# Will this change to a Trainium2 kernel pass its check?

The kernel runs 3 model parts in a row (siglip, confl, internlm) on the 8 cores of one Trainium2 chip. It is written with Tile and Bass and kept as a source tree under src/, which a build step joins into one file. The check builds it, runs it in the instruction-level simulator with the race detector on, and compares the outputs with a reference. The source before the change passes.

## The change

~~~diff
--- a/src/common/attention.py
+++ b/src/common/attention.py
@@ -24,18 +24,18 @@
     v.drain()
     v.tensor_scalar(P, P, sm[:, 2:3], None, ALU.mult).then_inc(s.at_p, 1)
 def turn(nc, a, s, n, i):
-    t, P, ps = nc.tensor, a["P"][:, i % 3, :], a.b16(5 + i % 2, 512)
+    t, P, ps = nc.tensor, a["P"][:, i % 3, :], a.f32(5 + i % 2)
     t.wait_ge(s.at_p, n + i + 1)
     if n + i > 1:
         t.wait_ge(s.at_c, n + i - 1)
     for c in range(4):
-        x = t.transpose(ps[:, c * 128 : c * 128 + 128], P[:, c * 128 : c * 128 + 128], a["ident"][:, :])
+        x = t.matmul(ps[:, c * 128 : c * 128 + 128], P[:, c * 128 : c * 128 + 128], a["ident"][:, :], start=True, stop=True, skip_group_check=True)
     x.then_inc(s.at_t, 1)
 def keep(nc, a, s, n, i):
     nc.scalar.wait_ge(s.at_t, n + i + 1)
     if n + i > 1:
         nc.scalar.wait_ge(s.at_v, n + i - 1)
-    nc.scalar.copy(a["PT"][:, i % 2, :], a.b16(5 + i % 2, 512)).then_inc(s.at_c, 1)
+    nc.scalar.copy(a["PT"][:, i % 2, :], a.f32(5 + i % 2)).then_inc(s.at_c, 1)
 def region(a, i, dh, rows):
     lo = rows * (i % 2)
     return a.bank[PV[i // 4][i % 2]][lo : lo + dh, 0:256]
--- a/src/common/consts.py
+++ b/src/common/consts.py
@@ -7,8 +7,6 @@
     p.memset(ident[:, :], 1.0)
     p.drain()
     p.affine_select(ident[:, :], ident[:, :], [[-1, 128]], ALU.is_equal, 0.0, base=0, channel_multiplier=1).then_inc(s.con_pool, 1)
-    v.memset(a["rowS"][:, :], 0.0).then_inc(s.con_rows, 1)
-    v.memset(a["rowC"][:, :], 0.0).then_inc(s.con_rows, 1)
     for i, value in enumerate((0.0, 1e-06, 0.0, 1e-05)):
         v.memset(a["eps"][:, i : i + 1], value)
     v.memset(sel[:, :, :], 0.0)
--- a/src/common/plan.py
+++ b/src/common/plan.py
@@ -14,7 +14,7 @@
 def tables():
     yield chain(0, 2176, ("ident", [128, 128], BF), ("sel", [128, 2, 32], BF), ("gsum", [128, 128], F), ("selg", [4, 128], BF), ("perm", [128, 128], BF),
                 ("fold", [128, 32], F), ("ident32", [128, 128], F), ("eps", [128, 4], F))
-    yield chain(2176, 11072, ("colS", [128, 48], BF), ("colC", [128, 96], BF), ("rowS", [128, 128], BF), ("rowC", [128, 128], BF), ("vecS", [128, 64], F), ("vecC", [128, 128], F),
+    yield chain(2176, 11072, ("colS", [128, 18], BF), ("vecS", [128, 64], F), ("vecC", [128, 128], F),
                 ("brow", [4, 8, 288], BF), ("gout", [128, 2, 256], F), ("qkvb", [128, 6], F))
     yield chain(11072, 22528, ("xown", [128, 2, 288], F), ("xn0", [128, 288], BF), ("xn1", [128, 288], BF), ("tmp0", [128, 288], F), ("tmp1", [128, 288], F),
                 ("xt0", [128, 288], BF), ("xt1", [128, 288], BF), ("hsend0", [128, 288], BF), ("hsend1", [128, 288], BF), ("st", [128, 2, 6], F),
@@ -39,4 +39,6 @@
                 ("cw_pw1", [128, 2, 8, 128], BF), ("cw_pw2", [128, 1, 1024], BF), ("cw_f2up", [128, 8, 512], BF), ("cw_f2down", [128, 4, 1024], BF))
     yield chain(128480, 144864, ("iw_qkv", [128, 16, 512], BF))
     yield chain(175584, SLAB, ("kTc", [128, 128, 128], BF), ("ics", [128, 2, 64], BF))
+    yield chain(175584, SLAB, ("rowC", [1, 14336], BF))
+    yield chain(144864, 175584, ("rowS", [1, 5632], BF))
 
--- a/src/common/sems.py
+++ b/src/common/sems.py
@@ -1,6 +1,6 @@
 LOCAL = """up_pe up_act dn_pe dn_act dn_dve
 at_s at_m at_e at_p at_t at_c at_v at_x
-con_pool con_dve con_rows fin fin1 fin2 res_in vec_in2 n1_dve n1_pe n1_evd n1_act qk_pe qk_dve qk_act v_pe v_act v_dve res_pe res_act
+con_pool con_dve col_act fin fin1 fin2 res_in vec_in2 n1_dve n1_pe n1_evd n1_act qk_pe qk_dve qk_act v_pe v_act v_dve res_pe res_act
 vec_in cst_dve cst_pool vec_pe vec_dve rot_pe rot_dve rot_act tab_pe tab_dve
 glu_pe glu_act glu_dve cv_pe cv_dve cv_tr cv_act
 sent kt_pe kt_act il_pe il_dve il_act fold_dve il_fold fold_pe fold_w hand_pe y_dve""".split()
--- a/src/common/vectors.py
+++ b/src/common/vectors.py
@@ -3,32 +3,34 @@
 ALU = mybir.AluOpType
 class Vectors:
     def __init__(self):
-        self.width, self.nrows, self.col, self.loads, self.rows = 0, 0, {}, [], {}
-    def columns(self, name, ap, parts=128):
-        k = ap.shape[0] // parts
-        self.col[name] = self.width
-        self.loads.append((False, slice(0, parts), slice(self.width, self.width + k), ap.rearrange("(p k) -> p k", p=parts)))
-        self.width += k
-    def row(self, name, ap):
-        n, w = ap.shape
-        self.rows[name] = self.nrows
-        self.loads.append((True, slice(self.nrows, self.nrows + n), slice(0, w), ap))
-        self.nrows += n
-    def close(self):
-        self.col |= {n: self.width + r for n, r in self.rows.items()}
-def load(eng, vec, cols, rows, sem):
-    for turned, p, f, ap in vec.loads:
-        eng.dma_start(out=(rows if turned else cols)[p, f], in_=ap).then_inc(sem, 16)
-def finish(nc, a, vec, cols, rows, out, bank, loaded, pe, dve, gains=()):
-    v, ps, n, w = nc.vector, a.b16(bank, 128), vec.nrows, vec.width
-    nc.tensor.wait_ge(*loaded)
-    nc.tensor.transpose(ps[:, 0:n], rows[0:n, :], a["ident"][0:n, 0:n]).then_inc(pe[0], 1)
-    v.wait_ge(*loaded)
-    v.tensor_copy(out[:, 0:w], cols[:, 0:w])
-    v.wait_ge(pe[0], pe[1] + 1)
-    x = v.tensor_copy(out[:, w : w + n], ps[:, 0:n])
+        self.n, self.w, self.col, self.loads, self.cuts = 0, 0, {}, [], []
+    def add(self, name, ap, k=1, blocks=1):
+        n = ap.shape[0]
+        self.col[name] = self.w
+        self.loads.append((self.n, n, ap))
+        for b in range(blocks):
+            m = n // blocks
+            for c in range(k):
+                self.cuts.append((self.w, self.n + b * m + c, m // k, k))
+                self.w += 1
+        self.n += n
+def load(eng, vec, row, sem):
+    for lo, n, ap in vec.loads:
+        eng.dma_start(out=row[:, lo : lo + n], in_=ap.rearrange("(r n) -> r n", r=1)).then_inc(sem, 16)
+def columns(nc, a, vec, row, bank, loaded, sem, part=slice(None)):
+    t, one = nc.tensor, a["ident"][0:1, 0:1]
+    if not part.start:
+        t.matmul(a.f32(bank, vec.w), a["ident"][:, :], a["sel"][:, 0, 16:17].broadcast_to([128, vec.w]), start=True, stop=True, skip_group_check=True)
+    t.wait_ge(*loaded)
+    for w, lo, n, k in vec.cuts[part]:
+        x = t.matmul(a.f32(bank)[0:n, w : w + 1], row[:, lo : lo + (n - 1) * k + 1 : k], one, start=True, stop=True, skip_group_check=True)
+    x.then_inc(sem, 1)
+def keep(nc, a, vec, bank, out, ready, sem, gains=()):
+    v = nc.vector
+    v.wait_ge(*ready)
+    x = v.tensor_copy(out[:, 0 : vec.w], a.f32(bank, vec.w))
     v.drain()
     for lo, hi in gains:
         x = v.tensor_scalar(out[:, lo:hi], out[:, lo:hi], FACTOR, None, ALU.mult)
-    x.then_inc(dve[0], 1)
+    x.then_inc(sem, 1)
 
--- a/src/confl/plan.py
+++ b/src/confl/plan.py
@@ -4,13 +4,15 @@
 GAINS = ("g_f1", "g_a", "g_c", "g_f2")
 def vectors(vec, ins, pid):
     g = lambda n: ins[f"confl_{n}"]
-    for n in GAINS + ("b_f1", "b_a", "b_c", "b_f2", "b_f1up", "b_f2up"):
-        vec.columns(n, g(n))
+    for n in GAINS + ("b_f1", "b_a", "b_c", "b_f2"):
+        vec.add(n, g(n), 8)
+    for n in ("b_f1up", "b_f2up"):
+        vec.add(n, g(n), 4)
     for n in ("b_q", "b_k", "b_v", "g_dw", "b_dw"):
-        vec.row(n, g(n).rearrange("(h e) -> h e", h=1))
+        vec.add(n, g(n))
     for i, n in enumerate(("b_u", "b_gate")):
-        vec.row(n, g("b_pw1")[bass.ds(pid * 128 + 1024 * i, 128)].rearrange("(h e) -> h e", h=1))
-    vec.row("taps", g("taps"))
+        vec.add(n, g("b_pw1")[bass.ds(pid * 128 + 1024 * i, 128)])
+    vec.add("taps", g("taps").rearrange("j c -> (j c)"), 1, 15)
 def rows(w, k):
     return w.rearrange("(p c) n -> p c n", c=k)
 def load(nc, a, stream, ins, pid):
@@ -23,7 +25,7 @@
         put(WQ + i, a["cw_qkv"][:, i, :, :], rows(g(f"w_{n}"), 8))
     put(WO, a["cw_o"][:, :, :], rows(g("w_o"), 1))
     for i, n in enumerate(("cos", "sin")):
-        put(COS + i, a["cs"][:, i, :, :], g(n).rearrange("(t p) e -> p t e", p=128))
+        put(COS + i, a["cs"][:, i, :, :], g(n).rearrange("(p t) e -> p t e", t=4))
     row("b_f1down")
     row("b_o")
     for i in range(2):
--- a/src/confl/tables.py
+++ b/src/confl/tables.py
@@ -31,8 +31,8 @@
         x = t.matmul(a.f32(4)[:, i * 256 : i * 256 + 256], a["selg"][:, :], a["brow"][:, 6 + i, 0:256], start=True, stop=True, skip_group_check=True)
     x.then_inc(s.tab_pe, 1)
     v.wait_ge(s.tab_pe, 2)
-    v.tensor_copy(a["cosT"][:, :], a.b16(7)[:, 0:512])
-    v.tensor_copy(a["sinT"][:, :], a.b16(7)[:, 512:1024])
+    for i, dst in enumerate((a["cosT"], a["sinT"])):
+        v.tensor_copy(dst[:, :].rearrange("e (p t) -> e t p", t=4), a.b16(7)[:, 512 * i : 512 * i + 512].rearrange("e (t p) -> e t p", t=4))
     v.tensor_scalar(a["gout"][:, 0, :], a.f32(4, 256), FACTOR, None, ALU.mult)
     v.tensor_copy(a["gout"][:, 1, :], a.f32(4)[:, 256:512]).then_inc(s.tab_dve, 1)
 
--- a/src/internlm/keys.py
+++ b/src/internlm/keys.py
@@ -7,9 +7,9 @@
         ps, n = a.b16(banks[i]), 2 * c + i
         if n > 1:
             t.wait_ge(s.kt_act, n - 1)
-        for b in range(GROUP):
-            x = t.transpose(ps[:, b * 128 : b * 128 + 128], a["kTc"][:, GROUP * n + b, :], a["ident"][:, :])
+        for i_s in range(GROUP):
+            x = t.transpose(ps[:, i_s * 128 : i_s * 128 + 128], a["kTc"][:, GROUP * n + i_s, :], a["ident"][:, :])
         x.then_inc(s.kt_pe, 1)
         nc.scalar.wait_ge(s.kt_pe, n + 1)
-        nc.scalar.copy(a["kTc"][:, GROUP * n : GROUP * n + GROUP, :].rearrange("p b s -> p (b s)"), ps).then_inc(s.kt_act, 1)
+        nc.scalar.copy(a["kTc"][:, GROUP * n : GROUP * n + GROUP, :].rearrange("p s b -> p (s b)"), ps).then_inc(s.kt_act, 1)
 
--- a/src/internlm/plan.py
+++ b/src/internlm/plan.py
@@ -1,14 +1,13 @@
 KEYS = 32
-VALS = KEYS + 8
-W = VALS + 2
-VALS2 = W + 6
-WO, ICOS, ISIN = range(VALS2 + 2, VALS2 + 5)
+W = KEYS + 8
+VALS = W + 6
+WO, ICOS, ISIN = range(W + 8, W + 11)
+VALS2 = W + 11
 KB, VB = 16, 32
 def vectors(vec, ins):
-    for i in range(2):
-        vec.columns(f"ilm_g{i}", ins["internlm_g_a"][1024 * i : 1024 * i + 1024])
+    vec.add("ilm_g", ins["internlm_g_a"], 8, 2)
 def keys(nc, a, stream, ins):
-    src = ins["internlm_k_past"].rearrange("b k s e -> s (b k) e")
+    src = ins["internlm_k_past"].rearrange("b k s e -> b (k s) e")
     for c in range(8):
         stream.load(nc.sync, KEYS + c, a["kTc"][:, KB * c : KB * c + KB, :], src[:, KB * c : KB * c + KB, :])
 def values(nc, a, stream, ins, part):
--- a/src/internlm/scores.py
+++ b/src/internlm/scores.py
@@ -9,7 +9,7 @@
     t.wait_ge(s.il_dve, 4)
     t.wait_ge(s.kt_act, 16)
     for b in range(B):
-        x = t.matmul(out[:, b, :], a["kTc"][:, b, :], a["qI"][:, b, :], start=b == 0, stop=b == B - 1, skip_group_check=True)
+        x = t.matmul(out[:, b, :], a["kTc"][:, :, b], a["qI"][:, b, :], start=b == 0, stop=b == B - 1, skip_group_check=True)
     x.then_inc(s.il_pe, 1)
     nc.scalar.wait_ge(s.il_pe, 4)
     nc.scalar.copy(a["sT"][:, :], ps).then_inc(s.il_act, 1)
--- a/src/schedule.py
+++ b/src/schedule.py
@@ -19,55 +19,56 @@
 LATER = "y2 mixI y1_0 hI it1 it2 rot vN snew qb qI sT im isum iP iPb idiag iPT".split()
 def prologue(nc, a, s, stream, ins, vs, vc):
     splan.vectors(vs, ins)
+    vectors.load(nc.gpsimd, vs, a["rowS"], s.vec_in)
     splan.load(nc, a, stream, ins)
-    nc.scalar.wait_ge(s.con_rows, 1)
-    vectors.load(nc.scalar, vs, a["colS"], a["rowS"], s.vec_in)
     consts.make(nc, a, s)
     pid = nc.sync.partition_id()
     entry.residual_load(nc, a, s, ins, pid)
     splan.load_rest(nc, a, stream, ins)
     cplan.vectors(vc, ins, pid)
     iplan.vectors(vc, ins)
-    vc.close()
+    vectors.load(nc.sync, vc, a["rowC"], s.vec_in2)
+    nc.sync.wait_ge(s.vec_dve, 1)
     cplan.load(nc, a, stream, ins, pid)
-    nc.sync.wait_ge(s.con_rows, 2)
-    vectors.load(nc.sync, vc, a["colC"], a["rowC"], s.vec_in2)
+    nc.sync.wait_ge(s.vec_pe, 3)
     iplan.keys(nc, a, stream, ins)
     nc.tensor.wait_ge(s.con_dve, 1)
-    warm(nc, a, 20, 4)
+    vectors.columns(nc, a, vs, a["rowS"], 7, (s.vec_in, 16 * len(vs.loads)), s.vec_pe, slice(0, 18))
+    nc.scalar.wait_ge(s.vec_pe, 1)
+    nc.scalar.copy(a["colS"][:, :], a.f32(7, 18)).then_inc(s.col_act, 1)
+    nc.tensor.wait_ge(s.col_act, 1)
+    vectors.columns(nc, a, vs, a["rowS"], 7, (s.vec_in, 16 * len(vs.loads)), s.vec_pe, slice(18, None))
+    vectors.columns(nc, a, vc, a["rowC"], 3, (s.vec_in2, 16 * len(vc.loads)), s.vec_pe)
 def later_loads(nc, a, s, stream, ins):
-    nc.sync.wait_ge(s.v_pe, 4)
-    iplan.values(nc, a, stream, ins, 0)
     nc.sync.wait_ge(s.gat[1], 48)
     iplan.weights(nc, a, stream, ins)
+    iplan.values(nc, a, stream, ins, 0)
+    iplan.last(nc, a, stream, ins)
+    nc.sync.wait_ge(s.gat[1], 96)
     iplan.values(nc, a, stream, ins, 1)
-    iplan.last(nc, a, stream, ins)
 def blocks(nc, a, s, stream, vs, vc, full):
     S, C = (lambda n: a["vecS"][:, vs.col[n] :]), (lambda n: a["vecC"][:, vc.col[n] :])
     C1 = lambda n: C(n)[:, 0:1]
-    raw = lambda n: a["colS"][:, vs.col[n] : vs.col[n] + 9]
     key = lambda c: keys.chunk(nc, a, s, stream, c, (4, 7))
     got = lambda h, k, row, factor: chain.collect(nc, a, s, h, k, cplan.ROW[row][1], factor, stream.at(cplan.ROW[row][0]))
     take = lambda h: chain.handover(nc, a, s, h, 1, 288, stream.at(splan.BD))
     go = lambda h, k, n: chain.settle(nc, a, s, h, k, C(f"g_{n}"), C(f"b_{n}"))
-    loaded, g = (s.vec_in, 16 * len(vs.loads)), vs.col["g_m"]
+    g = vs.col["g_m"]
+    gains = [(vc.col[n], vc.col[n] + w) for n, w in (("g_f1", 32), ("ilm_g", 16), ("g_dw", 1))]
     def finish():
-        vectors.finish(nc, a, vs, a["colS"], a["rowS"], a["vecS"], 7, loaded, (s.vec_pe, 0), (s.vec_dve, 0), ((g, g + 9),))
-        nc.scalar.wait_ge(s.vec_dve, 1)
-        nc.vector.wait_ge(s.vec_dve, 1)
-        nc.tensor.wait_ge(s.vec_dve, 1)
-    siglip.start(nc, a, s, stream, loaded, raw("b_a"), raw("g_a"), S("b_q"), finish)
+        vectors.keep(nc, a, vs, 7, a["vecS"], (s.vec_pe, 2), s.vec_dve, ((g, g + 9),))
+        vectors.keep(nc, a, vc, 3, a["vecC"], (s.vec_pe, 3), s.vec_dve, gains)
+        nc.scalar.wait_ge(s.vec_dve, 2)
+        nc.tensor.wait_ge(s.vec_dve, 2)
+    siglip.start(nc, a, s, stream, S("b_q"), finish)
     siglip.mixes(nc, a, s, stream, S("g_m"), S("b_m"))
     nc.tensor.wait_ge(s.at_x, 4)
     key(0)
     up_bias = a["vecS"][:, vs.col["b_up"] : vs.col["b_up"] + 4], S("b_up_t")
     siglip.up(nc, a, s, stream, 0, up_bias)
-    gains = [(vc.col[n], vc.col[n] + 8) for n in cplan.GAINS + ("ilm_g0", "ilm_g1")] + [(vc.col["g_dw"], vc.col["g_dw"] + 1)]
     nc.tensor.wait_ge(s.kt_act, 2)
-    vectors.finish(nc, a, vc, a["colC"], a["rowC"], a["vecC"], 4, (s.vec_in2, 16 * len(vc.loads)), (s.vec_pe, 1), (s.vec_dve, 1), gains)
     tables.expand(nc, a, s, stream, C("taps"))
     siglip.down(nc, a, s, stream, 0)
-    nc.tensor.wait_ge(s.vec_dve, 2)
     tables.turn(nc, a, s, stream)
     siglip.up(nc, a, s, stream, 1, up_bias)
     take(0)
@@ -100,9 +101,9 @@
     for h in range(2):
         conv.glu(nc, a, s, stream, h, 4, C1)
     nc.tensor.wait_ge(s.kt_act, 6)
-    iqkv.fold(nc, a, s, stream, C("ilm_g0"), 0)
+    iqkv.fold(nc, a, s, stream, C("ilm_g"), 0)
     conv.taps(nc, a, s)
-    iqkv.fold(nc, a, s, stream, C("ilm_g1"), 1)
+    iqkv.fold(nc, a, s, stream, C("ilm_g")[:, 8:], 1)
     warm(nc, a, 20, 2)
     conv.norm(nc, a, s, C1)
     for h in range(2):
--- a/src/siglip/layer.py
+++ b/src/siglip/layer.py
@@ -3,17 +3,15 @@
 from src.siglip import entry, plan, qkv
 from src.siglip.config import D, DH, FF, K, W
 ACT = mybir.ActivationFunctionType
-def start(nc, a, s, stream, loaded, bias, gain, rows, finish):
-    nc.tensor.wait_ge(*loaded)
-    qkv.fold(nc, a, s, stream, bias)
+def start(nc, a, s, stream, rows, finish):
+    qkv.fold(nc, a, s, stream)
     entry.residual(nc, a, s)
     for pair in range(2):
         for j in range(2):
             entry.statistics(nc, a, 2 * pair + j, stream.at(plan.X0 + 2 * pair + j))
         entry.normalize(nc, a, s, pair)
         if pair == 0:
-            nc.vector.wait_ge(*loaded)
-            qkv.scale(nc, a, s, gain)
+            qkv.scale(nc, a, s)
         for j in range(2):
             entry.turn(nc, a, s, 2 * pair + j)
             entry.keep(nc, a, s, 2 * pair + j)
--- a/src/siglip/plan.py
+++ b/src/siglip/plan.py
@@ -1,14 +1,13 @@
-from src.siglip.config import DH, QKV
+from src.siglip.config import DH
 X0, X1, X2, X3, WQ, WK, WV, WO, UP, DOWN, DOWN_T, BO, BD = range(13)
 def vectors(vec, ins):
     g = lambda n: ins[f"siglip_{n}"]
-    for n in ("g_a", "b_a", "g_m", "b_m"):
-        vec.columns(n, g(n))
-    vec.columns("b_up", g("b_up")[0:512])
+    for n in ("b_a", "g_a", "g_m", "b_m"):
+        vec.add(n, g(n), 9)
     for n in ("b_q", "b_k", "b_v"):
-        vec.row(n, g(n).rearrange("(h e) -> h e", e=DH))
-    vec.row("b_up_t", g("b_up")[512:538].rearrange("(h e) -> h e", h=1))
-    vec.close()
+        vec.add(n, g(n), 1, 2)
+    vec.add("b_up", g("b_up")[0:512], 4)
+    vec.add("b_up_t", g("b_up")[512:538])
 def rows(w, k):
     return w.rearrange("(p c) n -> p c n", c=k)
 def load(nc, a, stream, ins):
@@ -16,8 +15,8 @@
     x = g("x").rearrange("(t p) n -> p t n", p=128)
     for t, eng in enumerate((nc.sync, nc.scalar, nc.sync, nc.scalar)):
         stream.load(eng, X0 + t, a["xnat"][:, t, :], x[:, t, :])
-    for i, n in enumerate(("w_q", "w_k", "w_v")):
-        stream.load(nc.sync, WQ + i, a["sw_qkv"][:, i, :, :], rows(g(n), 9))
+    for i, (n, eng) in enumerate((("w_q", nc.sync), ("w_k", nc.scalar), ("w_v", nc.sync))):
+        stream.load(eng, WQ + i, a["sw_qkv"][:, i, :, :], rows(g(n), 9))
 def load_rest(nc, a, stream, ins):
     g = lambda n: ins[f"siglip_{n}"]
     put = lambda i, out, in_: stream.load(nc.sync, i, out, in_)
--- a/src/siglip/qkv.py
+++ b/src/siglip/qkv.py
@@ -4,8 +4,9 @@
 ALU = mybir.AluOpType
 ACT = mybir.ActivationFunctionType
 BANKS = (4, 7, 5, 6)
-def fold(nc, a, s, stream, bias):
-    t, w, ps = nc.tensor, a["sw_qkv"], a.f32(4, 6)
+def fold(nc, a, s, stream):
+    t, w, ps, bias = nc.tensor, a["sw_qkv"], a.f32(4, 6), a["colS"][:, 0:9]
+    t.wait_ge(s.col_act, 1)
     for i in range(3):
         t.wait_ge(*stream.at(plan.WQ + i))
         for hd in range(HEADS):
@@ -13,8 +14,9 @@
             for c in range(K):
                 x = t.matmul(out, w[:, i, c, hd * DH : hd * DH + DH], bias[:, c : c + 1], start=c == 0, stop=c == K - 1, skip_group_check=True)
         x.then_inc(s.fold_pe, 1)
-def scale(nc, a, s, gain):
-    w = a["sw_qkv"]
+def scale(nc, a, s):
+    w, gain = a["sw_qkv"], a["colS"][:, 9:18]
+    nc.vector.wait_ge(s.col_act, 1)
     for i in range(3):
         nc.vector.wait_ge(s.fold_pe, i + 1)
         nc.vector.tensor_tensor(w[:, i, :, :], w[:, i, :, :], gain.unsqueeze(2).broadcast_to([128, K, QKV]), ALU.mult).then_inc(s.fold_w, 1)
~~~

## Review

The diff moves rowS to offset 144864 and rowC to offset 175584 in src/common/plan.py, and shrinks the chain at 2176. Which tables share bytes with those two ranges, and what does the memory layout check about overlap?

~~~text
$ cat -n src/common/plan.py | sed -n '1,60p'
1	from concourse import mybir
2	BF, F = mybir.dt.bfloat16, mybir.dt.float32
3	SLAB = 208896
4	def chain(o, end, *items):
5	    out = {}
6	    for name, shape, dtype in items:
7	        n = 4 if dtype == F else 2
8	        for s in shape[1:]:
9	            n *= s
10	        out[name] = (o, shape, dtype)
11	        o += -(-n // 32) * 32
12	    assert o <= end, (items[0][0], o, end)
13	    return out
14	def tables():
15	    yield chain(0, 2176, ("ident", [128, 128], BF), ("sel", [128, 2, 32], BF), ("gsum", [128, 128], F), ("selg", [4, 128], BF), ("perm", [128, 128], BF),
16	                ("fold", [128, 32], F), ("ident32", [128, 128], F), ("eps", [128, 4], F))
17	    yield chain(2176, 11072, ("colS", [128, 48], BF), ("colC", [128, 96], BF), ("rowS", [128, 128], BF), ("rowC", [128, 128], BF), ("vecS", [128, 64], F), ("vecC", [128, 128], F),
18	                ("brow", [4, 8, 288], BF), ("gout", [128, 2, 256], F), ("qkvb", [128, 6], F))
19	    yield chain(11072, 22528, ("xown", [128, 2, 288], F), ("xn0", [128, 288], BF), ("xn1", [128, 288], BF), ("tmp0", [128, 288], F), ("tmp1", [128, 288], F),
20	                ("xt0", [128, 288], BF), ("xt1", [128, 288], BF), ("hsend0", [128, 288], BF), ("hsend1", [128, 288], BF), ("st", [128, 2, 6], F),
21	                ("mv", [128, 2, 2], F), ("tot", [128, 2, 4], F), ("nw", [128, 2, 2, 4], F), ("y0_0", [128, 288], BF), ("y0_1", [128, 288], BF), ("y1_0", [128, 256], BF), ("y1_1", [128, 256], BF), ("y2", [128, 256], BF))
22	    yield chain(22528, 55296, ("hall0", [128, 8, 288], BF), ("hall1", [128, 8, 288], BF), ("part0", [128, 2, 1152], BF), ("part1", [128, 2, 1152], BF),
23	                ("recv0", [128, 2, 1152], BF), ("recv1", [128, 2, 1152], BF), ("hid0", [128, 5, 256], BF), ("hid1", [128, 5, 256], BF))
24	    yield chain(22528, 50176, ("h1", [128, 9, 512], BF), ("xnat", [128, 4, 1152], BF), ("xn1_0", [128, 1152], BF), ("xn1_1", [128, 1152], BF),
25	                ("st1", [128, 4, 3, 6], F), ("mv1", [128, 4, 2], F), ("nx1", [128, 2, 2], F), ("nw1", [128, 2, 2, 2], F), ("x64", [64, 1152], BF))
26	    yield chain(55296, 67776, ("qT", [128, 2, 512], BF), ("kT", [128, 2, 512], BF), ("V", [128, 4, 144], BF), ("P", [128, 3, 512], BF),
27	                ("PT", [128, 2, 512], BF), ("mixT", [128, 2, 512], BF), ("sm", [128, 4, 4], F))
28	    yield chain(67776, 86272, ("cs", [128, 2, 4, 32], BF), ("cexp", [128, 8, 128], BF), ("cosT", [128, 512], BF), ("sinT", [128, 512], BF), ("swap", [128, 128], BF),
29	                ("diag", [128, 15, 128], BF), ("uT", [128, 526], BF), ("qraw", [128, 512], BF), ("kraw", [128, 512], BF), ("vraw", [128, 2, 256], BF), ("rt", [128, 2, 256], F),
30	                ("sig", [128, 2, 256], F), ("cst", [128, 4, 6], F), ("cmv", [128, 4, 2], F), ("csq", [128, 2, 4], F), ("ctot", [128, 2, 4], F), ("cstall", [128, 8, 8], F), ("cn", [128, 4, 128], BF))
31	    yield chain(67776, 86272, ("hI", [128, 8, 128], BF), ("it1", [128, 384], F), ("it2", [128, 384], F), ("rot", [128, 384], F), ("vN", [128, 128], BF),
32	                ("snew", [128, 2], F), ("qb", [128, 256], BF), ("qI", [128, 128, 2], BF), ("sT", [128, 256], F), ("im", [128, 4], F), ("isum", [128, 8], F),
33	                ("iP", [128, 2, 128], F), ("iPb", [128, 2, 128], BF), ("idiag", [128, 2, 128], BF), ("iPT", [128, 128, 2], BF), ("mixI", [128, 256], BF))
34	    yield chain(94880, 128480, ("sw_qkv", [128, 3, 9, 144], BF), ("sw_o", [72, 2, 1152], BF), ("sw_up", [128, 9, 538], BF), ("sw_down", [128, 5, 1152], BF))
35	    yield chain(86272, 102656, ("vC0", [128, 64, 128], BF))
36	    yield chain(102656, 110848, ("iw_o", [128, 2, 2048], BF))
37	    yield chain(112096, 128480, ("vC1", [128, 64, 128], BF))
38	    yield chain(128480, 175584, ("cw_f1up", [128, 8, 512], BF), ("cw_f1down", [128, 4, 1024], BF), ("cw_qkv", [128, 3, 8, 128], BF), ("cw_o", [128, 1, 1024], BF),
39	                ("cw_pw1", [128, 2, 8, 128], BF), ("cw_pw2", [128, 1, 1024], BF), ("cw_f2up", [128, 8, 512], BF), ("cw_f2down", [128, 4, 1024], BF))
40	    yield chain(128480, 144864, ("iw_qkv", [128, 16, 512], BF))
41	    yield chain(175584, SLAB, ("kTc", [128, 128, 128], BF), ("ics", [128, 2, 64], BF))
~~~

The tables show rowS at 144864 over cw_qkv, cw_o and cw_pw1, and rowC at 175584 over kTc; the printed lines do not show an overlap check. The diff parks vecS sums in bank 7 and vecC sums in bank 3 until finish in siglip.start, which calls entry.turn and entry.normalize. Which banks and waits does src/siglip/entry.py use?

~~~text
$ cat -n src/siglip/entry.py | sed -n '1,60p'
1	from concourse import bass, mybir
2	from src.common.rsqrt import FACTOR, rsqrt
3	from src.siglip import plan
4	from src.siglip.config import EPS, K, W
5	ALU = mybir.AluOpType
6	CUT = 5
7	def statistics(nc, a, t, loaded):
8	    v, x, st = nc.vector, a["xnat"][:, t, :], a["st1"][:, t, :, :]
9	    v.wait_ge(*loaded)
10	    for i in range(3):
11	        v.bn_stats(st[:, i, :], x[:, i * 384 : i * 384 + 384])
12	    v.drain()
13	    v.bn_aggr(a["mv1"][:, t, :], st)
14	def normalize(nc, a, s, pair):
15	    v, mv, nx = nc.vector, a["mv1"], a["nx1"][:, pair, :]
16	    v.drain()
17	    v.tensor_scalar(nx, mv[:, 2 * pair : 2 * pair + 2, 1], -1.0, -EPS, ALU.mult, ALU.add)
18	    r = rsqrt(v, nx, a["nw1"][:, pair, :, :])
19	    v.drain()
20	    v.tensor_scalar(r, r, FACTOR, None, ALU.mult)
21	    v.drain()
22	    for j in range(2):
23	        t = 2 * pair + j
24	        if pair:
25	            v.wait_ge(s.n1_pe, 2 * j + 2)
26	        v.tensor_scalar(a[f"xn1_{j}"][:, :], a["xnat"][:, t, :], mv[:, t, 0:1], r[:, j : j + 1], ALU.subtract, ALU.mult).then_inc(s.n1_dve, 1)
27	def turn(nc, a, s, t):
28	    p, xn = nc.tensor, a[f"xn1_{t % 2}"][:, :].rearrange("r (p c) -> r c p", c=K)
29	    p.wait_ge(s.n1_dve, t + 1)
30	    for first, last, b, sem in ((0, CUT, 0, s.n1_act), (CUT, K, 2, s.n1_evd)):
31	        if t > 1:
32	            p.wait_ge(sem, t - 1)
33	        for c in range(first, last):
34	            o = (c - first) * 128
35	            i = p.transpose(a.b16(b + t % 2)[:, o : o + 128], xn[:, c, :], a["ident"][:, :])
36	        i.then_inc(s.n1_pe, 1)
37	def keep(nc, a, s, t):
38	    out = a["h1"][:, :, t * 128 : t * 128 + 128]
39	    view = lambda b, n: a.b16(b + t % 2)[:, 0 : n * 128].rearrange("p (c t) -> p c t", c=n)
40	    nc.scalar.wait_ge(s.n1_pe, 2 * t + 1)
41	    nc.scalar.copy(out[:, 0:CUT, :], view(0, CUT)).then_inc(s.n1_act, 1)
42	    nc.vector.wait_ge(s.n1_pe, 2 * t + 2)
43	    nc.vector.tensor_copy(out[:, CUT:K, :], view(2, K - CUT)).then_inc(s.n1_evd, 1)
44	def residual_load(nc, a, s, ins, pid):
45	    for t in range(4):
46	        nc.sync.dma_start(out=a["x64"][16 * t : 16 * t + 16, :], in_=ins["siglip_x"][bass.ds(pid * 16 + 128 * t, 16), :]).then_inc(s.res_in, 16)
47	def residual(nc, a, s):
48	    nc.tensor.wait_ge(s.res_in, 64)
49	    for h in range(2):
50	        ps, r = a.f32(5 + h, W), slice(32 * h, 32 * h + 32)
51	        for g in range(4):
52	            i = nc.tensor.matmul(ps[32 * g : 32 * g + 32, :], a["ident"][r, r], a["x64"][r, W * g : W * g + W], start=True, stop=True, skip_group_check=True)
53	        i.then_inc(s.res_pe, 1)
54	        nc.scalar.wait_ge(s.res_pe, h + 1)
55	        nc.scalar.copy(a["xown"][:, h, 0:W], ps).then_inc(s.res_act, 1)
~~~

The printed tables leave open where vecS and vecC are copied out. The diff passes finish into siglip.start in src/siglip/layer.py. At which point of that function does finish run, and which tensor, scalar and vector work comes before it?

~~~text
$ cat -n src/siglip/layer.py | sed -n '1,60p'
1	from concourse import mybir
2	from src.common import attention, exchange, mlp, own
3	from src.siglip import entry, plan, qkv
4	from src.siglip.config import D, DH, FF, K, W
5	ACT = mybir.ActivationFunctionType
6	def start(nc, a, s, stream, loaded, bias, gain, rows, finish):
7	    nc.tensor.wait_ge(*loaded)
8	    qkv.fold(nc, a, s, stream, bias)
9	    entry.residual(nc, a, s)
10	    for pair in range(2):
11	        for j in range(2):
12	            entry.statistics(nc, a, 2 * pair + j, stream.at(plan.X0 + 2 * pair + j))
13	        entry.normalize(nc, a, s, pair)
14	        if pair == 0:
15	            nc.vector.wait_ge(*loaded)
16	            qkv.scale(nc, a, s, gain)
17	        for j in range(2):
18	            entry.turn(nc, a, s, 2 * pair + j)
19	            entry.keep(nc, a, s, 2 * pair + j)
20	        if pair == 0:
21	            finish()
22	            qkv.biases(nc, a, s, rows)
23	        qkv.keys(nc, a, s, pair)
24	    qkv.keep(nc, a, s)
25	    qkv.values(nc, a, s)
26	def mixes(nc, a, s, stream, gain, bias_m):
27	    q = lambda hd, t: a["qT"][0:DH, hd, t * 128 : t * 128 + 128]
28	    k = lambda hd: a["kT"][0:DH, hd, :]
29	    v = lambda c, hd: a["V"][:, c, hd * DH : hd * DH + DH]
30	    mix = lambda hd, h: a["mixT"][0:DH, hd, h * 256 : h * 256 + 256]
31	    bias = lambda hd: a["qkvb"][0:DH, 4 + hd : 5 + hd]
32	    nc.tensor.wait_ge(s.qk_dve, 2)
33	    nc.tensor.wait_ge(s.qk_act, 2)
34	    nc.tensor.wait_ge(s.v_act, 2)
35	    nc.tensor.wait_ge(s.v_dve, 2)
36	    nc.gpsimd.wait_ge(s.v_pe, 4)
37	    exchange.credit(nc, s, s.free, *(a[n][:] for n in ("recv0", "recv1", "hall0", "hall1")))
38	    nc.gpsimd.wait_ge(s.free, exchange.ARRIVE)
39	    hooks = {5: lambda: project(nc, a, s, stream, 0), 8: lambda: collect(nc, a, s, stream, 0)}
40	    nc.vector.wait_ge(s.res_act, 2)
41	    attention.run(nc, a, s, 0, q, k, v, mix, bias, DH, 0, hooks)
42	    project(nc, a, s, stream, 1, lambda: spread(nc, a, s, 0, gain, bias_m))
43	    collect(nc, a, s, stream, 1)
44	    spread(nc, a, s, 1, gain, bias_m)
45	def project(nc, a, s, stream, h, *hooks):
46	    lhs = lambda m, u: a["mixT"][0:DH, m, h * 256 + u * 128 : h * 256 + u * 128 + 128]
47	    ready = [(s.at_x, 2 * h + 1), (s.at_x, 2 * h + 2)]
48	    mlp.down(nc, a, s, h, (6 * h, 3 * h, 3 * h), D, lhs, [DH, DH], a["sw_o"], ready, stream.at(plan.WO), True, hooks)
49	    exchange.scatter(nc, s, a[f"recv{h}"][:, :, :], a[f"part{h}"][:, :, :], s.sct[h])
50	def spread(nc, a, s, h, gain, bias):
51	    own.average(nc, a, s, h, 0, a["eps"][:, 0:2])
52	    own.normalize(nc, a, s, h, 0, W, gain, bias)
53	    nc.gpsimd.wait_ge(s.own_dve[h], 2)
54	    exchange.gather(nc, s, a[f"hall{h}"][:, :, 0:W], a[f"hsend{h}"][:, 0:W], s.gat[h])
55	def up(nc, a, s, stream, h, bias):
56	    cols = a["sw_up"][:, :, 0:512].rearrange("p c (q m) -> p c m q", m=4)
57	    w = lambda c, m: cols[:, c, m, :] if m < 4 else a["sw_up"][:, c, 512:538]
58	    mlp.up(nc, a, s, h, 5 * h, K, w, FF, ACT.Gelu_apprx_tanh, lambda m: bias[0][:, m : m + 1] if m < 4 else bias[1][:, 0:1], 1, stream.at(plan.UP))
59	def down(nc, a, s, stream, h, hooks=()):
60	    lhs = lambda m, u: a[f"hid{h}"][0 : FF[m], m, u * 128 : u * 128 + 128]
~~~

finish runs after entry.turn of t=1, and entry.py line 35 puts that turn's chunks 5 to 8 in a.b16(2+1), while the diff parks vecC in a.f32(3). Do a.f32, a.b16 and bank name the same PSUM bytes, and who else uses banks 3 and 7?

~~~text
$ grep -rnE 'def f32|def b16|psum|\.bank\b|plan\.tables|tables\(\)|f32\((3|7)|b16\((3|7)|BANKS' src
src/schedule.py:146:    for table in plan.tables():
src/internlm/scores.py:18:        x = t.transpose(a.f32(3, 256)[:, g * 128 : g * 128 + 128], a["sT"][:, g * 128 : g * 128 + 128], a["ident32"][:, :])
src/internlm/scores.py:21:    v, sc = a.f32(3, 256).rearrange("p (g s) -> p g s", g=2), nc.scalar
src/common/arena.py:5:BANKS = 8
src/common/arena.py:12:        self.bank = [nc.alloc_psum_tensor(f"bank{i}", [128, 512], F32) for i in range(BANKS)]
src/common/arena.py:21:        return [self.t[n][(slice(None),) * len(self.t[n].shape)] for n in names] + [self.bank[b][:, :] for b in banks]
src/common/arena.py:24:    def f32(self, i, n=512):
src/common/arena.py:25:        return self.bank[i][:, 0:n]
src/common/arena.py:26:    def b16(self, i, n=1024):
src/common/arena.py:27:        return self.bank[i][:, :].bitcast(BF16)[:, 0:n]
src/common/plan.py:14:def tables():
src/common/attention.py:41:    return a.bank[PV[i // 4][i % 2]][lo : lo + dh, 0:256]
src/confl/tables.py:27:        x = t.transpose(a.b16(7)[:, n * 128 : n * 128 + 128], a["cexp"][:, n, :], a["ident"][:, :])
src/confl/tables.py:34:    v.tensor_copy(a["cosT"][:, :], a.b16(7)[:, 0:512])
src/confl/tables.py:35:    v.tensor_copy(a["sinT"][:, :], a.b16(7)[:, 512:1024])
src/siglip/qkv.py:6:BANKS = (4, 7, 5, 6)
src/siglip/qkv.py:34:        ps = a.f32(BANKS[g])[0:DH, h * 256 : h * 256 + 256]
src/siglip/qkv.py:41:        ps, b = a.f32(BANKS[g])[0:DH, :], a["qkvb"][0:DH, g : g + 1]
~~~

arena.py lines 12 and 24 to 27 answer yes: f32 and b16 view one tensor per bank, so bank 3 is shared. Next, src/schedule.py: which calls lie around its table and arena setup at line 146?

~~~text
$ cat -n src/schedule.py | sed -n '96,165p'
96	    key(1)
97	    key(2)
98	    nc.tensor.wait_ge(s.dn_act, 30)
99	    nc.tensor.wait_ge(s.dn_dve, 10)
100	    for h in range(2):
101	        conv.glu(nc, a, s, stream, h, 4, C1)
102	    nc.tensor.wait_ge(s.kt_act, 6)
103	    iqkv.fold(nc, a, s, stream, C("ilm_g0"), 0)
104	    conv.taps(nc, a, s)
105	    iqkv.fold(nc, a, s, stream, C("ilm_g1"), 1)
106	    warm(nc, a, 20, 2)
107	    conv.norm(nc, a, s, C1)
108	    for h in range(2):
109	        conv.project(nc, a, s, stream, h, (40 + 4 * h, 30 + 2 * h, 10 + 2 * h))
110	    nc.tensor.wait_ge(s.cv_dve, 4)
111	    for j, h in enumerate((1, 0)):
112	        key(3 + 2 * j)
113	        got(h, 4, "b_pw2", 1.0)
114	        go(h, 4, "f2")
115	        key(4 + 2 * j)
116	    key(7)
117	    up2 = lambda j, h: ff.up(nc, a, s, stream, h, "f2", 18 + 4 * j, 5, C("b_f2up"), cplan.F2UP)
118	    down2 = lambda j, h, *hooks: ff.down(nc, a, s, stream, h, "f2", 18 + 4 * j, (48 + 4 * j, 34 + 4 * j, 14), cplan.F2DOWN, hooks)
119	    up2(0, 1)
120	    down2(0, 1)
121	    ff.send(nc, a, s, 1)
122	    up2(1, 0)
123	    got(1, 5, "b_f2down", 0.5)
124	    def last_norm():
125	        chain.mean(nc, a, s, 1, 5)
126	        chain.final(nc, a, s, 1, 5)
127	    down2(1, 0, last_norm)
128	    spread.run(nc, a, s, 3, 11)
129	    ff.send(nc, a, s, 0)
130	    nc.gpsimd.wait_ge(s.gat[1], 96)
131	def tail(nc, a, s, stream, full):
132	    got = lambda: chain.collect(nc, a, s, 0, 5, cplan.ROW["b_f2down"][1], 0.5, stream.at(cplan.B_F2))
133	    outputs.send(nc, s, full[1], a["y1_1"][:, :], 1, s.yout1)
134	    iqkv.project(nc, a, s, 6, got)
135	    chain.mean(nc, a, s, 0, 5)
136	    iqkv.rotate(nc, a, s, stream)
137	    chain.final(nc, a, s, 0, 5)
138	    nc.gpsimd.wait_ge(s.y_dve, 4)
139	    outputs.send(nc, s, full[1], a["y1_0"][:, :], 0, s.yout1)
140	    scores.cached(nc, a, s)
141	    scores.softmax(nc, a, s)
142	def run(tc, ins, outs):
143	    nc = tc.nc
144	    ins = {n: t[(slice(None),) * len(t.shape)] for n, t in ins.items()}
145	    a = Arena(nc, plan.SLAB)
146	    for table in plan.tables():
147	        a.place(table)
148	    s, stream = Sems(tc), Stream(tc)
149	    vs, vc = vectors.Vectors(), vectors.Vectors()
150	    full = [nc.dram_tensor(f"full{i}", list(o.shape), BF) for i, o in enumerate(outs)]
151	    with tc.tile_critical(name="blocks", done={(s.fin, 1): a.listed(None, range(8), LATER) + [full[0][:, :]]}):
152	        prologue(nc, a, s, stream, ins, vs, vc)
153	        later_loads(nc, a, s, stream, ins)
154	        blocks(nc, a, s, stream, vs, vc, full)
155	        for sem, n in ((s.gat[1], 96), (s.y_dve, 3), (s.yout0, 16 * 8), (s.il_dve, 1), (s.dn_act, 42), (s.dn_dve, 14), (s.up_act, 26), stream.at(iplan.ISIN)):
156	            nc.sync.wait_ge(sem, n)
157	        nc.sync.nop().then_inc(s.fin, 1)
158	    outputs.store(nc.sync, outs[0], full[0])
159	    with tc.tile_critical(name="tail", done={(s.fin1, 1): a.listed(TAIL, (0, 1, 2, 3, 4, 5)) + [full[1][:, :]]}):
160	        tail(nc, a, s, stream, full)
161	        for sem, n in ((s.il_dve, 7), (s.yout1, 16 * 8)):
162	            nc.sync.wait_ge(sem, n)
163	        nc.sync.nop().then_inc(s.fin1, 1)
164	    outputs.store(nc.sync, outs[1], full[1])
165	    with tc.tile_critical(name="last", done={(s.fin2, 1): a.listed(LAST, (0, 1, 2, 3, 5, 6)) + [full[2][:, :]]}):
~~~

The diff also drops its wait on loaded from start and relies on sel column 16 being zero and on con_dve. Which engine writes ident and sel in src/common/consts.py, and what does con_dve promise?

~~~text
$ cat -n src/common/consts.py | sed -n '1,45p'
1	from concourse import mybir
2	ALU = mybir.AluOpType
3	AX = mybir.AxisListType
4	def make(nc, a, s):
5	    p, v = nc.gpsimd, nc.vector
6	    ident, sel, gsum, selg, perm, fold = (a[n] for n in ("ident", "sel", "gsum", "selg", "perm", "fold"))
7	    p.memset(ident[:, :], 1.0)
8	    p.drain()
9	    p.affine_select(ident[:, :], ident[:, :], [[-1, 128]], ALU.is_equal, 0.0, base=0, channel_multiplier=1).then_inc(s.con_pool, 1)
10	    v.memset(a["rowS"][:, :], 0.0).then_inc(s.con_rows, 1)
11	    v.memset(a["rowC"][:, :], 0.0).then_inc(s.con_rows, 1)
12	    for i, value in enumerate((0.0, 1e-06, 0.0, 1e-05)):
13	        v.memset(a["eps"][:, i : i + 1], value)
14	    v.memset(sel[:, :, :], 0.0)
15	    v.wait_ge(s.con_pool, 1)
16	    v.drain()
17	    v.tensor_copy(a["ident32"][:, :], ident[:, :])
18	    v.tensor_reduce(fold[:, :], ident[:, :].rearrange("p (g t) -> p t g", g=4), AX.X, ALU.add)
19	    v.tensor_copy(selg[:, :].rearrange("p (g t) -> p g t", g=4), ident[0:4, 0:4].unsqueeze(2).broadcast_to([4, 4, 32]))
20	    src = ident[:, :].rearrange("p (g u i) -> p g u i", g=4, u=2)[:, :, 1, :].unsqueeze(1).broadcast_to([128, 2, 4, 16])
21	    v.tensor_copy(perm[:, :].rearrange("p (r g i) -> p r g i", r=2, g=4), src)
22	    v.drain()
23	    v.tensor_scalar(gsum[:, :].rearrange("p (g t) -> p g t", g=4), fold[:, :].unsqueeze(1).broadcast_to([128, 4, 32]), 0.25, None, ALU.mult)
24	    v.drain()
25	    v.tensor_reduce(fold[:, 0:16], ident[:, :].rearrange("p (r i) -> p i r", r=8), AX.X, ALU.add)
26	    v.drain()
27	    v.tensor_copy(sel[:, 0, 0:16], fold[:, 0:16])
28	    v.tensor_copy(sel[:, 1, 16:32], fold[:, 0:16]).then_inc(s.con_dve, 1)
~~~

entry.py line 35 and arena.py line 27 place turn 1 over the vecC columns. The other parked bank is 7, which qkv.py line 6 lists in BANKS. Does any code in src/siglip/qkv.py write bank 7 before finish, and who reads the fold result in bank 4?

~~~text
$ cat -n src/siglip/qkv.py | sed -n '1,70p'
1	from concourse import mybir
2	from src.siglip import plan
3	from src.siglip.config import DH, HEADS, K, QKV, SCALE
4	ALU = mybir.AluOpType
5	ACT = mybir.ActivationFunctionType
6	BANKS = (4, 7, 5, 6)
7	def fold(nc, a, s, stream, bias):
8	    t, w, ps = nc.tensor, a["sw_qkv"], a.f32(4, 6)
9	    for i in range(3):
10	        t.wait_ge(*stream.at(plan.WQ + i))
11	        for hd in range(HEADS):
12	            out = ps[0:DH, 2 * i + hd : 2 * i + hd + 1]
13	            for c in range(K):
14	                x = t.matmul(out, w[:, i, c, hd * DH : hd * DH + DH], bias[:, c : c + 1], start=c == 0, stop=c == K - 1, skip_group_check=True)
15	        x.then_inc(s.fold_pe, 1)
16	def scale(nc, a, s, gain):
17	    w = a["sw_qkv"]
18	    for i in range(3):
19	        nc.vector.wait_ge(s.fold_pe, i + 1)
20	        nc.vector.tensor_tensor(w[:, i, :, :], w[:, i, :, :], gain.unsqueeze(2).broadcast_to([128, K, QKV]), ALU.mult).then_inc(s.fold_w, 1)
21	def biases(nc, a, s, rows):
22	    nc.vector.wait_ge(s.fold_pe, 3)
23	    nc.vector.tensor_tensor(a["qkvb"][0:DH, :], a.f32(4, 6)[0:DH, :], rows[0:DH, 0:6], ALU.add).then_inc(s.fold_dve, 1)
24	def keys(nc, a, s, h):
25	    t, h1, w = nc.tensor, a["h1"], a["sw_qkv"]
26	    t.wait_ge(s.n1_act, 2 * h + 2)
27	    t.wait_ge(s.n1_evd, 2 * h + 2)
28	    if not h:
29	        t.wait_ge(s.fold_dve, 1)
30	        t.wait_ge(s.res_act, 2)
31	    for g in range(4):
32	        i, hd = g // 2, g % 2
33	        t.wait_ge(s.fold_w, i + 1)
34	        ps = a.f32(BANKS[g])[0:DH, h * 256 : h * 256 + 256]
35	        for c in range(K):
36	            x = t.matmul(ps, w[:, i, c, hd * DH : hd * DH + DH], h1[:, c, h * 256 : h * 256 + 256], start=c == 0, stop=c == K - 1, skip_group_check=True)
37	        x.then_inc(s.qk_pe, 1)
38	def keep(nc, a, s):
39	    for g in range(4):
40	        i, hd = g // 2, g % 2
41	        ps, b = a.f32(BANKS[g])[0:DH, :], a["qkvb"][0:DH, g : g + 1]
42	        if i:
43	            nc.scalar.wait_ge(s.qk_pe, 5 + g)
44	            nc.scalar.activation(a["kT"][0:DH, hd, :], ps, ACT.Identity, bias=b).then_inc(s.qk_act, 1)
45	        else:
46	            nc.vector.wait_ge(s.qk_pe, 5 + g)
47	            nc.vector.tensor_scalar(a["qT"][0:DH, hd, :], ps, b, SCALE, ALU.add, ALU.mult).then_inc(s.qk_dve, 1)
48	def values(nc, a, s):
49	    t, h1, w = nc.tensor, a["h1"], a["sw_qkv"]
50	    t.wait_ge(s.fold_w, 3)
51	    for u in range(4):
52	        ps = a.f32(u, QKV)
53	        for c in range(K):
54	            x = t.matmul(ps, h1[:, c, u * 128 : u * 128 + 128], w[:, 2, c, :], start=c == 0, stop=c == K - 1)
55	        x.then_inc(s.v_pe, 1)
56	        eng, sem = ((nc.scalar, s.v_act), (nc.vector, s.v_dve))[u % 2]
57	        eng.wait_ge(s.v_pe, u + 1)
58	        (eng.tensor_copy if u % 2 else eng.copy)(a["V"][:, u, 0:QKV], ps).then_inc(sem, 1)
~~~

qkv.py line 34 writes bank 7 only in keys, after finish, which qkv.py line 29 orders by fold_dve; consts.py lines 14, 27 and 28 show that sel column 16 of half 0 stays zero. Bank 3 remains open in its effect. Which lib files track unwritten or foreign contents of PSUM on a read?

~~~text
$ grep -rnE 'uninit|unwritten|stale|never written|released|race.?detect|pending.?zero|zero.?region' lib/concourse
(library or docs, not printed)
~~~

The schedule lines show sync waiting at the end for gat[1] 96, and the diff adds an earlier sync wait for it and one for vec_dve. Which other places put work on the sync engine, and who waits on vec_dve, vec_pe or con_rows?

~~~text
$ grep -rnE 'nc\.sync|s\.gat\b|vec_dve|vec_pe|con_rows|vec_in|VALS2?\b' src
src/schedule.py:23:    nc.scalar.wait_ge(s.con_rows, 1)
src/schedule.py:24:    vectors.load(nc.scalar, vs, a["colS"], a["rowS"], s.vec_in)
src/schedule.py:26:    pid = nc.sync.partition_id()
src/schedule.py:33:    nc.sync.wait_ge(s.con_rows, 2)
src/schedule.py:34:    vectors.load(nc.sync, vc, a["colC"], a["rowC"], s.vec_in2)
src/schedule.py:39:    nc.sync.wait_ge(s.v_pe, 4)
src/schedule.py:41:    nc.sync.wait_ge(s.gat[1], 48)
src/schedule.py:53:    loaded, g = (s.vec_in, 16 * len(vs.loads)), vs.col["g_m"]
src/schedule.py:55:        vectors.finish(nc, a, vs, a["colS"], a["rowS"], a["vecS"], 7, loaded, (s.vec_pe, 0), (s.vec_dve, 0), ((g, g + 9),))
src/schedule.py:56:        nc.scalar.wait_ge(s.vec_dve, 1)
src/schedule.py:57:        nc.vector.wait_ge(s.vec_dve, 1)
src/schedule.py:58:        nc.tensor.wait_ge(s.vec_dve, 1)
src/schedule.py:67:    vectors.finish(nc, a, vc, a["colC"], a["rowC"], a["vecC"], 4, (s.vec_in2, 16 * len(vc.loads)), (s.vec_pe, 1), (s.vec_dve, 1), gains)
src/schedule.py:70:    nc.tensor.wait_ge(s.vec_dve, 2)
src/schedule.py:92:    nc.gpsimd.wait_ge(s.gat[1], 48)
src/schedule.py:130:    nc.gpsimd.wait_ge(s.gat[1], 96)
src/schedule.py:155:        for sem, n in ((s.gat[1], 96), (s.y_dve, 3), (s.yout0, 16 * 8), (s.il_dve, 1), (s.dn_act, 42), (s.dn_dve, 14), (s.up_act, 26), stream.at(iplan.ISIN)):
src/schedule.py:156:            nc.sync.wait_ge(sem, n)
src/schedule.py:157:        nc.sync.nop().then_inc(s.fin, 1)
src/schedule.py:158:    outputs.store(nc.sync, outs[0], full[0])
src/schedule.py:162:            nc.sync.wait_ge(sem, n)
src/schedule.py:163:        nc.sync.nop().then_inc(s.fin1, 1)
src/schedule.py:164:    outputs.store(nc.sync, outs[1], full[1])
src/schedule.py:173:    outputs.store(nc.sync, outs[2], full[2])
src/internlm/mix.py:13:            t.wait_ge(*stream.at((plan.VALS2 if part else plan.VALS) + c // plan.VB))
src/internlm/spread.py:24:    exchange.gather(nc, s, a["hall1"][:, :, 0:256], hs, s.gat[1])
src/internlm/plan.py:2:VALS = KEYS + 8
src/internlm/plan.py:3:W = VALS + 2
src/internlm/plan.py:4:VALS2 = W + 6
src/internlm/plan.py:5:WO, ICOS, ISIN = range(VALS2 + 2, VALS2 + 5)
src/internlm/plan.py:13:        stream.load(nc.sync, KEYS + c, a["kTc"][:, KB * c : KB * c + KB, :], src[:, KB * c : KB * c + KB, :])
src/internlm/plan.py:18:        stream.load(nc.sync, (VALS2 if part else VALS) + c, a[f"vC{part}"][:, VB * c : VB * c + VB, :], src[:, lo : lo + VB, :])
src/internlm/plan.py:25:            stream.load(nc.sync, i, out, w[1024 * t : 1024 * t + 1024, :].rearrange("(p c) n -> p c n", c=8))
src/internlm/plan.py:29:    stream.load(nc.sync, WO, a["iw_o"][:, :, :], ins["internlm_w_o"].rearrange("(g p) n -> p g n", p=128))
src/internlm/plan.py:31:        stream.load(nc.sync, i, a["ics"][:, i - ICOS, :], ins[f"internlm_{n}"].broadcast_to([128, 64]))
src/internlm/qkv.py:18:    v.wait_ge(s.gat[1], ARRIVE * arrived)
src/internlm/qkv.py:19:    nc.scalar.wait_ge(s.gat[1], ARRIVE * arrived)
src/common/mlp.py:7:    t.wait_ge(s.gat[h], ARRIVE * arrived)
src/common/consts.py:10:    v.memset(a["rowS"][:, :], 0.0).then_inc(s.con_rows, 1)
src/common/consts.py:11:    v.memset(a["rowC"][:, :], 0.0).then_inc(s.con_rows, 1)
(51 lines in all)
~~~

The earlier schedule lines began at 96. The diff also changes prologue and blocks above that, where got, take and the first vecC readers are issued. In which order do these lines issue the prologue and first blocks, and what stands before siglip.start on tensor?

~~~text
$ cat -n src/schedule.py | sed -n '18,95p'
18	LAST = "vN idiag iPT vC0 vC1 mixI iw_o part0 recv0 perm y1_1 sel y2"
19	LATER = "y2 mixI y1_0 hI it1 it2 rot vN snew qb qI sT im isum iP iPb idiag iPT".split()
20	def prologue(nc, a, s, stream, ins, vs, vc):
21	    splan.vectors(vs, ins)
22	    splan.load(nc, a, stream, ins)
23	    nc.scalar.wait_ge(s.con_rows, 1)
24	    vectors.load(nc.scalar, vs, a["colS"], a["rowS"], s.vec_in)
25	    consts.make(nc, a, s)
26	    pid = nc.sync.partition_id()
27	    entry.residual_load(nc, a, s, ins, pid)
28	    splan.load_rest(nc, a, stream, ins)
29	    cplan.vectors(vc, ins, pid)
30	    iplan.vectors(vc, ins)
31	    vc.close()
32	    cplan.load(nc, a, stream, ins, pid)
33	    nc.sync.wait_ge(s.con_rows, 2)
34	    vectors.load(nc.sync, vc, a["colC"], a["rowC"], s.vec_in2)
35	    iplan.keys(nc, a, stream, ins)
36	    nc.tensor.wait_ge(s.con_dve, 1)
37	    warm(nc, a, 20, 4)
38	def later_loads(nc, a, s, stream, ins):
39	    nc.sync.wait_ge(s.v_pe, 4)
40	    iplan.values(nc, a, stream, ins, 0)
41	    nc.sync.wait_ge(s.gat[1], 48)
42	    iplan.weights(nc, a, stream, ins)
43	    iplan.values(nc, a, stream, ins, 1)
44	    iplan.last(nc, a, stream, ins)
45	def blocks(nc, a, s, stream, vs, vc, full):
46	    S, C = (lambda n: a["vecS"][:, vs.col[n] :]), (lambda n: a["vecC"][:, vc.col[n] :])
47	    C1 = lambda n: C(n)[:, 0:1]
48	    raw = lambda n: a["colS"][:, vs.col[n] : vs.col[n] + 9]
49	    key = lambda c: keys.chunk(nc, a, s, stream, c, (4, 7))
50	    got = lambda h, k, row, factor: chain.collect(nc, a, s, h, k, cplan.ROW[row][1], factor, stream.at(cplan.ROW[row][0]))
51	    take = lambda h: chain.handover(nc, a, s, h, 1, 288, stream.at(splan.BD))
52	    go = lambda h, k, n: chain.settle(nc, a, s, h, k, C(f"g_{n}"), C(f"b_{n}"))
53	    loaded, g = (s.vec_in, 16 * len(vs.loads)), vs.col["g_m"]
54	    def finish():
55	        vectors.finish(nc, a, vs, a["colS"], a["rowS"], a["vecS"], 7, loaded, (s.vec_pe, 0), (s.vec_dve, 0), ((g, g + 9),))
56	        nc.scalar.wait_ge(s.vec_dve, 1)
57	        nc.vector.wait_ge(s.vec_dve, 1)
58	        nc.tensor.wait_ge(s.vec_dve, 1)
59	    siglip.start(nc, a, s, stream, loaded, raw("b_a"), raw("g_a"), S("b_q"), finish)
60	    siglip.mixes(nc, a, s, stream, S("g_m"), S("b_m"))
61	    nc.tensor.wait_ge(s.at_x, 4)
62	    key(0)
63	    up_bias = a["vecS"][:, vs.col["b_up"] : vs.col["b_up"] + 4], S("b_up_t")
64	    siglip.up(nc, a, s, stream, 0, up_bias)
65	    gains = [(vc.col[n], vc.col[n] + 8) for n in cplan.GAINS + ("ilm_g0", "ilm_g1")] + [(vc.col["g_dw"], vc.col["g_dw"] + 1)]
66	    nc.tensor.wait_ge(s.kt_act, 2)
67	    vectors.finish(nc, a, vc, a["colC"], a["rowC"], a["vecC"], 4, (s.vec_in2, 16 * len(vc.loads)), (s.vec_pe, 1), (s.vec_dve, 1), gains)
68	    tables.expand(nc, a, s, stream, C("taps"))
69	    siglip.down(nc, a, s, stream, 0)
70	    nc.tensor.wait_ge(s.vec_dve, 2)
71	    tables.turn(nc, a, s, stream)
72	    siglip.up(nc, a, s, stream, 1, up_bias)
73	    take(0)
74	    siglip.down(nc, a, s, stream, 1, (lambda: go(0, 1, "f1"),))
75	    up1 = lambda h: ff.up(nc, a, s, stream, h, "f1", 10 + 4 * h, 2, C("b_f1up"), cplan.F1UP)
76	    down1 = lambda h, *hooks: ff.down(nc, a, s, stream, h, "f1", 10 + 4 * h, (24 + 4 * h, 18 + 4 * h, 6), cplan.F1DOWN, hooks)
77	    up1(0)
78	    take(1)
79	    down1(0, lambda: go(1, 1, "f1"))
80	    ff.send(nc, a, s, 0)
81	    up1(1)
82	    got(0, 2, "b_f1down", 0.5)
83	    down1(1, lambda: go(0, 2, "a"))
84	    ff.send(nc, a, s, 1)
85	    cqkv.project(nc, a, s, stream, 0, 3, (26, 6), C1, lambda: got(1, 2, "b_f1down", 0.5))
86	    go(1, 2, "a")
87	    cqkv.rotate(nc, a, s, 0)
88	    warm(nc, a, 16, 4)
89	    cqkv.project(nc, a, s, stream, 1, 3, (26, 6), C1)
90	    warm(nc, a, 10, 4)
91	    cqkv.rotate(nc, a, s, 1)
92	    nc.gpsimd.wait_ge(s.gat[1], 48)
93	    for h in range(2):
94	        outputs.send(nc, s, full[0], a[f"y0_{h}"][:, :], h, s.yout0)
95	    attn.run(nc, a, s, stream, 8, 4, (32, 26, 6), lambda h: got(h, 3, "b_o", 1.0), lambda h: go(h, 3, "c"))
~~~

No line with con_rows, vec_pe or vec_dve appears outside schedule.py and consts.py in the 40 of 51 lines shown; the lib grep pointed at bass2jax.py and bass_utils.py for outputs, without a PSUM check shown. Do removed tiles keep a use, who reads cs, and where is Stream defined?

~~~text
$ grep -rnE 'colC|colS|rowC|rowS|"cs"|kTc|k_past|class Stream|class Sems|TAIL =|def warm|partition_id' src
src/schedule.py:17:TAIL = "hI it1 it2 rot vN snew qb qI sT im isum iP iPb idiag iPT hall1 ident ident32 ics iw_qkv kTc xown recv0 sel selg brow st mv tot nw gout gsum eps y1_0 y1_1"
src/schedule.py:24:    vectors.load(nc.scalar, vs, a["colS"], a["rowS"], s.vec_in)
src/schedule.py:26:    pid = nc.sync.partition_id()
src/schedule.py:34:    vectors.load(nc.sync, vc, a["colC"], a["rowC"], s.vec_in2)
src/schedule.py:48:    raw = lambda n: a["colS"][:, vs.col[n] : vs.col[n] + 9]
src/schedule.py:55:        vectors.finish(nc, a, vs, a["colS"], a["rowS"], a["vecS"], 7, loaded, (s.vec_pe, 0), (s.vec_dve, 0), ((g, g + 9),))
src/schedule.py:67:    vectors.finish(nc, a, vc, a["colC"], a["rowC"], a["vecC"], 4, (s.vec_in2, 16 * len(vc.loads)), (s.vec_pe, 1), (s.vec_dve, 1), gains)
src/internlm/plan.py:11:    src = ins["internlm_k_past"].rearrange("b k s e -> s (b k) e")
src/internlm/plan.py:13:        stream.load(nc.sync, KEYS + c, a["kTc"][:, KB * c : KB * c + KB, :], src[:, KB * c : KB * c + KB, :])
src/internlm/scores.py:12:        x = t.matmul(out[:, b, :], a["kTc"][:, b, :], a["qI"][:, b, :], start=b == 0, stop=b == B - 1, skip_group_check=True)
src/internlm/keys.py:11:            x = t.transpose(ps[:, b * 128 : b * 128 + 128], a["kTc"][:, GROUP * n + b, :], a["ident"][:, :])
src/internlm/keys.py:14:        nc.scalar.copy(a["kTc"][:, GROUP * n : GROUP * n + GROUP, :].rearrange("p b s -> p (b s)"), ps).then_inc(s.kt_act, 1)
src/common/warm.py:1:def warm(nc, a, n, bank):
src/common/split.py:7:CACHE = ["internlm_k_past", "internlm_v_past"]
src/common/stream.py:2:class Stream:
src/common/consts.py:10:    v.memset(a["rowS"][:, :], 0.0).then_inc(s.con_rows, 1)
src/common/consts.py:11:    v.memset(a["rowC"][:, :], 0.0).then_inc(s.con_rows, 1)
src/common/plan.py:17:    yield chain(2176, 11072, ("colS", [128, 48], BF), ("colC", [128, 96], BF), ("rowS", [128, 128], BF), ("rowC", [128, 128], BF), ("vecS", [128, 64], F), ("vecC", [128, 128], F),
src/common/plan.py:28:    yield chain(67776, 86272, ("cs", [128, 2, 4, 32], BF), ("cexp", [128, 8, 128], BF), ("cosT", [128, 512], BF), ("sinT", [128, 512], BF), ("swap", [128, 128], BF),
src/common/plan.py:41:    yield chain(175584, SLAB, ("kTc", [128, 128, 128], BF), ("ics", [128, 2, 64], BF))
src/common/sems.py:9:class Sems:
src/confl/tables.py:7:    v, cs, ident = nc.vector, a["cs"], a["ident"]
src/confl/plan.py:26:        put(COS + i, a["cs"][:, i, :, :], g(n).rearrange("(t p) e -> p t e", p=128))
~~~

The grep shows no use of colC outside schedule.py and the tables in src/common/plan.py, cs read at confl/tables.py line 7, and Stream at src/common/stream.py line 2. The diff renumbers stream indices in internlm/plan.py and moves w_k to scalar. Does Stream depend on the order of loads or on the queue?

~~~text
$ cat -n src/common/stream.py | sed -n '1,40p'
1	RING = 16
2	class Stream:
3	    def __init__(self, tc):
4	        self.ring = [tc.alloc_semaphore(f"load{i}") for i in range(RING)]
5	    def at(self, i):
6	        return self.ring[i % RING], 16 * (i // RING + 1)
7	    def load(self, eng, i, out, in_):
8	        if i >= RING:
9	            eng.wait_ge(self.ring[i % RING], 16 * (i // RING))
10	        eng.dma_start(out=out, in_=in_).then_inc(self.ring[i % RING], 16)
~~~

By stream.py lines 8 to 10, a load from index 16 on waits for the index 16 below it, whichever engine carries it. Old and new indices there look sound, though lines in confl/plan.py giving 16 to 31 were not read. The open question is what the check reports for bank 3: an ordered overwrite inside one bank tensor.

## Verdict

1. The change turns the vectors into columns on tensor in the prologue: vecS in bank 7, vecC in bank 3. keep copies both out in finish. Before, vecC went through colC, rowC and bank 4 after up of half 0.
2. Bank 3 fires. layer.py lines 17 to 21 run turn and keep for t=0 and t=1 before finish. entry.py line 35 with t=1 transposes chunks 5 to 8 into a.b16(2+1), 4*128 bf16 values, 1024 bytes, which is f32 columns 0 to 255. arena.py lines 25 and 27 make both views one tensor. vecC holds at most 128 columns (plan.py line 17), so all its sums are lost.
3. Order: entry.py line 42 makes vector wait for n1_pe 4 before finish, so the read follows the overwrite. turn 3 follows tensor's wait for vec_dve 2. No race; the bytes are written, finite bf16 pairs.
4. Bank 7 is safe: qkv.py line 29 holds keys behind fold_dve, after finish.
5. rowS and rowC lie under cw_qkv and kTc; the new sync waits for vec_dve 1 and vec_pe 3 cover them.
6. sel column 16 is zero (consts.py lines 14, 27). Stream waits rest on index minus 16.
7. Open: other sync work inside the exchanges and the axes of k_past; both weigh little. Gains, biases and taps get normalised activations, likely finite, so outputs mismatch. A tracker of PSUM contents that would report a bad read was not seen.

Forecast: wrong values.

## The check

~~~text
tile_stack_siglip_confl_internlm.py: 37 modules, 1306 lines
Relative error of output 0 in the simulator: 3.739e-03
Relative error of output 1 in the simulator: 1.195e+00
Relative error of output 2 in the simulator: 1.222e+00
E   AssertionError: relative error 1.194516e+00 > 2e-2 in output 1
E   assert 1.1945160211556494 < 0.02
1 failed
~~~

## Finding the cause

The run shows wrong values: output 0 is right at 3.739e-03, outputs 1 and 2 are wrong, and no race or read complaint is printed, which fits vecC lost in bank 3 and vecS intact in bank 7. Which lines of src/common/vectors.py fix the bank columns that the sums are written to and read from?

~~~text
$ cat -n src/common/vectors.py | sed -n '1,40p'
1	from concourse import mybir
2	from src.common.rsqrt import FACTOR
3	ALU = mybir.AluOpType
4	class Vectors:
5	    def __init__(self):
6	        self.n, self.w, self.col, self.loads, self.cuts = 0, 0, {}, [], []
7	    def add(self, name, ap, k=1, blocks=1):
8	        n = ap.shape[0]
9	        self.col[name] = self.w
10	        self.loads.append((self.n, n, ap))
11	        for b in range(blocks):
12	            m = n // blocks
13	            for c in range(k):
14	                self.cuts.append((self.w, self.n + b * m + c, m // k, k))
15	                self.w += 1
16	        self.n += n
17	def load(eng, vec, row, sem):
18	    for lo, n, ap in vec.loads:
19	        eng.dma_start(out=row[:, lo : lo + n], in_=ap.rearrange("(r n) -> r n", r=1)).then_inc(sem, 16)
20	def columns(nc, a, vec, row, bank, loaded, sem, part=slice(None)):
21	    t, one = nc.tensor, a["ident"][0:1, 0:1]
22	    if not part.start:
23	        t.matmul(a.f32(bank, vec.w), a["ident"][:, :], a["sel"][:, 0, 16:17].broadcast_to([128, vec.w]), start=True, stop=True, skip_group_check=True)
24	    t.wait_ge(*loaded)
25	    for w, lo, n, k in vec.cuts[part]:
26	        x = t.matmul(a.f32(bank)[0:n, w : w + 1], row[:, lo : lo + (n - 1) * k + 1 : k], one, start=True, stop=True, skip_group_check=True)
27	    x.then_inc(sem, 1)
28	def keep(nc, a, vec, bank, out, ready, sem, gains=()):
29	    v = nc.vector
30	    v.wait_ge(*ready)
31	    x = v.tensor_copy(out[:, 0 : vec.w], a.f32(bank, vec.w))
32	    v.drain()
33	    for lo, hi in gains:
34	        x = v.tensor_scalar(out[:, lo:hi], out[:, lo:hi], FACTOR, None, ALU.mult)
35	    x.then_inc(sem, 1)
~~~

Output 0 being right leaves vecC as the likely source of the errors in outputs 1 and 2. One possible cure is to move its sums to another bank consistently. Which lines of the changed schedule.py name the banks, the Vectors objects and the counts of vec_pe and vec_dve?

~~~text
$ grep -rnE 'vectors\.|vec_pe|vec_dve|col_act|Vectors|warm\(' src/schedule.py
22:    vectors.load(nc.gpsimd, vs, a["rowS"], s.vec_in)
30:    vectors.load(nc.sync, vc, a["rowC"], s.vec_in2)
31:    nc.sync.wait_ge(s.vec_dve, 1)
33:    nc.sync.wait_ge(s.vec_pe, 3)
36:    vectors.columns(nc, a, vs, a["rowS"], 7, (s.vec_in, 16 * len(vs.loads)), s.vec_pe, slice(0, 18))
37:    nc.scalar.wait_ge(s.vec_pe, 1)
38:    nc.scalar.copy(a["colS"][:, :], a.f32(7, 18)).then_inc(s.col_act, 1)
39:    nc.tensor.wait_ge(s.col_act, 1)
40:    vectors.columns(nc, a, vs, a["rowS"], 7, (s.vec_in, 16 * len(vs.loads)), s.vec_pe, slice(18, None))
41:    vectors.columns(nc, a, vc, a["rowC"], 3, (s.vec_in2, 16 * len(vc.loads)), s.vec_pe)
59:        vectors.keep(nc, a, vs, 7, a["vecS"], (s.vec_pe, 2), s.vec_dve, ((g, g + 9),))
60:        vectors.keep(nc, a, vc, 3, a["vecC"], (s.vec_pe, 3), s.vec_dve, gains)
61:        nc.scalar.wait_ge(s.vec_dve, 2)
62:        nc.tensor.wait_ge(s.vec_dve, 2)
89:    warm(nc, a, 16, 4)
91:    warm(nc, a, 10, 4)
107:    warm(nc, a, 20, 2)
150:    vs, vc = vectors.Vectors(), vectors.Vectors()
~~~

Bank 7 holds vecS until finish, and qkv.py line 34 was seen to fill it only later. Sharing bank 7 with vecC needs two matmul groups with start set in one bank to leave each other's columns alone. What do the docs say of start and of the region it clears?

~~~text
$ grep -rnE 'start=True|skip_group_check|zero region|accumulation group|pending' docs
(library or docs, not printed)
~~~

docs/trainium-docs/memories/02-psum.md answers that a matmul with start set clears the has_written bits, and no data, of the bank that its output lies in, on the 32-partition quadrants that it writes; finished single matmuls in disjoint columns thus keep their values. Outputs 1 and 2 could have a second cause in the changed cos and sin layout. Does src/confl/tables.py treat cs in a way that matches its new column order?

~~~text
$ cat -n src/confl/tables.py | sed -n '1,40p'
1	from concourse import mybir
2	from src.common.rsqrt import FACTOR
3	from src.confl import plan
4	from src.confl.config import TAPS
5	ALU = mybir.AluOpType
6	def expand(nc, a, s, stream, taps):
7	    v, cs, ident = nc.vector, a["cs"], a["ident"]
8	    for i in range(2):
9	        v.wait_ge(*stream.at(plan.COS + i))
10	        for t in range(4):
11	            e = a["cexp"][:, 4 * i + t, :].rearrange("p (h z e) -> p h z e", h=2, z=2)
12	            src = cs[:, i, t, :].unsqueeze(1).broadcast_to([128, 2, 32])
13	            v.tensor_scalar(e[:, :, 0, :], src, -1.0 if i else 1.0, None, ALU.mult)
14	            x = v.tensor_copy(e[:, :, 1, :], src)
15	    x.then_inc(s.tab_dve, 1)
16	    sw = a["swap"][:, :].rearrange("p (b z e) -> p b z e", b=2, z=2)
17	    idv = ident[:, :].rearrange("p (b z e) -> p b z e", b=2, z=2)
18	    for z in range(2):
19	        v.tensor_copy(sw[:, :, z, :], idv[:, :, 1 - z, :])
20	    for j in range(TAPS):
21	        v.tensor_scalar(a["diag"][:, j, :], ident[:, :], taps[:, j : j + 1], None, ALU.mult)
22	    v.memset(a["uT"][:, :], 0.0).then_inc(s.tab_dve, 1)
23	def turn(nc, a, s, stream):
24	    t, v = nc.tensor, nc.vector
25	    t.wait_ge(s.tab_dve, 1)
26	    for n in range(8):
27	        x = t.transpose(a.b16(7)[:, n * 128 : n * 128 + 128], a["cexp"][:, n, :], a["ident"][:, :])
28	    x.then_inc(s.tab_pe, 1)
29	    for i in range(2):
30	        t.wait_ge(*stream.at(plan.G_OUT + i))
31	        x = t.matmul(a.f32(4)[:, i * 256 : i * 256 + 256], a["selg"][:, :], a["brow"][:, 6 + i, 0:256], start=True, stop=True, skip_group_check=True)
32	    x.then_inc(s.tab_pe, 1)
33	    v.wait_ge(s.tab_pe, 2)
34	    for i, dst in enumerate((a["cosT"], a["sinT"])):
35	        v.tensor_copy(dst[:, :].rearrange("e (p t) -> e t p", t=4), a.b16(7)[:, 512 * i : 512 * i + 512].rearrange("e (t p) -> e t p", t=4))
36	    v.tensor_scalar(a["gout"][:, 0, :], a.f32(4, 256), FACTOR, None, ALU.mult)
37	    v.tensor_copy(a["gout"][:, 1, :], a.f32(4)[:, 256:512]).then_inc(s.tab_dve, 1)
~~~

The new row layouts also feed vecC. A second cause would be a vector whose columns no longer follow the layout its reader expects. Which lines of src take columns of vecC, by C or C1 names?

~~~text
$ grep -rnE 'C1\(|[^A-Z]C\(|bias\(|col\(|taps\b' src
src/schedule.py:51:    C1 = lambda n: C(n)[:, 0:1]
src/schedule.py:55:    go = lambda h, k, n: chain.settle(nc, a, s, h, k, C(f"g_{n}"), C(f"b_{n}"))
src/schedule.py:70:    tables.expand(nc, a, s, stream, C("taps"))
src/schedule.py:76:    up1 = lambda h: ff.up(nc, a, s, stream, h, "f1", 10 + 4 * h, 2, C("b_f1up"), cplan.F1UP)
src/schedule.py:104:    iqkv.fold(nc, a, s, stream, C("ilm_g"), 0)
src/schedule.py:105:    conv.taps(nc, a, s)
src/schedule.py:106:    iqkv.fold(nc, a, s, stream, C("ilm_g")[:, 8:], 1)
src/schedule.py:118:    up2 = lambda j, h: ff.up(nc, a, s, stream, h, "f2", 18 + 4 * j, 5, C("b_f2up"), cplan.F2UP)
src/common/split.py:2:COLS = """siglip_w_q siglip_w_k siglip_w_v siglip_w_up confl_w_f1up confl_w_q confl_w_k confl_w_v confl_taps
src/common/mlp.py:17:        nc.scalar.activation(hid[0:rows, m, :], ps[0:rows, :], func, bias=bias(m)[0:rows, 0:1]).then_inc(s.up_act, 1)
src/common/own.py:53:    v.tensor_tensor(view(tmp), view(turned), col(gain), ALU.mult)
src/common/own.py:55:    v.tensor_tensor(view(hs), view(tmp), col(bias), ALU.add).then_inc(s.own_dve[h], 1)
src/common/attention.py:51:    nc.vector.tensor_scalar(mix(i % 2, i // 4), region(a, i, dh, rows), bias(i % 2), None, ALU.add).then_inc(s.at_x, 1)
src/confl/tables.py:6:def expand(nc, a, s, stream, taps):
src/confl/tables.py:21:        v.tensor_scalar(a["diag"][:, j, :], ident[:, :], taps[:, j : j + 1], None, ALU.mult)
src/confl/plan.py:15:    vec.add("taps", g("taps").rearrange("j c -> (j c)"), 1, 15)
src/confl/conv.py:25:def taps(nc, a, s):
~~~

tables.py lines 10 to 12 and 35 match the new cos and sin order, and schedule.py lines 104 to 106 match the columns of ilm_g, so those lines show no second cause. The patch copies both sums out before the first turns, which finish's own tensor wait then orders. Do outputs 1 and 2 then agree with the reference?

The check names output 1 at 1.195 and output 2 at 1.222, while output 0 is right. The change puts the confl and internlm vectors as columns into bank 3 in the prologue (schedule.py line 41) and copies them to vecC only in finish (line 60). In between, layer.py runs entry.turn and entry.keep for t=0 and t=1; for t=1, entry.py line 35 transposes four chunks of 128 bf16 values into a.b16(2+1), 1024 bytes, over f32 columns 0 to 255 of bank 3. Vector waits for those transposes in keep, so the order is fixed and no race appears, but vecC receives activations in place of gains, biases and taps. The tensor wait for vec_dve 2 at line 62 stands too late; issued ahead of the turns, it keeps bank 3 until vecC is copied.

~~~diff
--- a/src/siglip/layer.py
+++ b/src/siglip/layer.py
@@ -11,12 +11,12 @@
             entry.statistics(nc, a, 2 * pair + j, stream.at(plan.X0 + 2 * pair + j))
         entry.normalize(nc, a, s, pair)
         if pair == 0:
+            finish()
             qkv.scale(nc, a, s)
         for j in range(2):
             entry.turn(nc, a, s, 2 * pair + j)
             entry.keep(nc, a, s, 2 * pair + j)
         if pair == 0:
-            finish()
             qkv.biases(nc, a, s, rows)
         qkv.keys(nc, a, s, pair)
     qkv.keep(nc, a, s)
~~~

The check likely passes: finish now precedes the turns, so vecC gets the true sums, outputs 1 and 2 should drop below 2e-2, and output 0 should stay near 3.7e-03. No deadlock is expected, since vec_pe 3 is issued earlier on tensor.

~~~text
tile_stack_siglip_confl_internlm.py: 37 modules, 1306 lines
Relative error of output 0 in the simulator: 3.739e-03
Relative error of output 1 in the simulator: 5.089e-03
Relative error of output 2 in the simulator: 6.544e-03
1 passed
~~~

The fix was run again with one part left out at a time (lines of the changed kernel):
- src/siglip/layer.py:14: needed; without it: E   concourse.bass_interp.WorkerFailure: Worker process crashed during simulation: 1 (exit code 1), 2 (exit code 1), 3 (exit code 1), 4 (exit code 1), 5 (exit code 1), 6 (exit code 1), 7 (exit code 1)
- src/siglip/layer.py:19: needed; without it: E   AssertionError: relative error 1.194516e+00 > 2e-2 in output 1

## Why

In the changed kernel, vectors.columns puts the confl and internlm vectors as columns into bank 3 in the prologue, and finish copies them to vecC. In src/siglip/layer.py, finish stood after entry.turn and entry.keep of t=0 and t=1. For t=1, line 35 of src/siglip/entry.py transposes into the same bank, over f32 columns 0 to 255. Vector's wait for n1_pe 4 put the copy after those transposes. Output 1 was off by 1.194516; with finish moved ahead of the turns, by 5.089e-03. With the old call left in beside the early one, output 1 was off by 1.194516 again. In the versions that gave outputs, output 1 agreed where the last copy from a bank into vecC preceded tensor's first write to that bank after the columns, and disagreed where it followed.

Read before the verdict: src/common/plan.py:1-60, src/siglip/entry.py:1-60, src/siglip/layer.py:1-60, src/schedule.py:96-165, src/common/consts.py:1-45, src/siglip/qkv.py:1-70, src/schedule.py:18-95, src/common/stream.py:1-40.
